# Will this change to a Trainium2 kernel pass its check?

The kernel runs 3 model parts in a row (loftr, citri, dsdec) on the 8 cores of one Trainium2 chip. It is written with Tile and Bass and kept as a source tree under src/, which a build step joins into one file. The check builds it, runs it in the instruction-level simulator with the race detector on, and compares the outputs with a reference. The source before the change passes.

## The change

~~~diff
--- a/src/common/consts.py
+++ b/src/common/consts.py
@@ -10,6 +10,10 @@
     nc.gpsimd.wait_ge(k.pool, n.pool + 1)
     nc.gpsimd.affine_select(out=a.ident[:], in_=a.ident[:], compare_op=OP.not_equal, fill=1.0, base=0, pattern=[[-1, 128]], channel_multiplier=1).then_inc(k.pool, 1)
     return n._replace(dve=n.dve + 6, pool=n.pool + 2)
+def warm(k, n):
+    k.nc.tensor.wait_ge(k.dve, 1)
+    for i in range(36):
+        k.nc.tensor.matmul(k.a.f32(3)[:, 0:128], k.a.ones5[:], k.a.ones5[:], start=True, stop=True)
 def edges(k, pid):
     table = np.ones((8, 128, 4), np.float32)
     own = np.zeros(256, np.float32)
--- a/src/loftr/load.py
+++ b/src/loftr/load.py
@@ -1,19 +1,27 @@
 import concourse.bass as bass
-from src.common import consts
+from src.common import consts, stream
 WK, WV, WQ, WO, WMUP, WMDOWN = range(6)
-def stream(k):
-    weights = ((k.a.wk, "w_k"), (k.a.wv, "w_v"), (k.a.wq, "w_q"), (k.a.wo, "w_o"), (k.a.wmup, "w_mup"), (k.a.wmdown, "w_mdown"))
-    return [(tile[:], k.ins["loftr_" + name].rearrange("(b p) c -> p b c", p=128), ()) for tile, name in weights]
-def rows(k):
-    x, pid = k.ins["loftr_x"], k.nc.scalar.partition_id()
+def weights(k, names):
+    tiles = dict(w_k=k.a.wk, w_v=k.a.wv, w_q=k.a.wq, w_o=k.a.wo, w_mup=k.a.wmup, w_mdown=k.a.wmdown)
+    return [(tiles[name][:], k.ins["loftr_" + name].rearrange("(b p) c -> p b c", p=128), ()) for name in names]
+def start(k):
+    a, ins = k.a, k.ins
+    x, pid = ins["loftr_x"], k.nc.scalar.partition_id()
     for at, tile, first, n in ((pid * 116 + 90, 0, 0, 128), ((pid * 12 + 91) % 96, 1, 0, 5), (pid * 12, 1, 5, 17), (pid * 32 + 1024, 1, 22, 32)):
-        k.nc.scalar.dma_start(out=k.a.x[first:first + n, tile, :], in_=x[bass.ds(at, n), :]).then_inc(k.small[5 + tile], 16)
+        k.nc.scalar.dma_start(out=a.x[first:first + n, tile, :], in_=x[bass.ds(at, n), :]).then_inc(k.small[5 + tile], 16)
     consts.edges(k, pid)
-def vectors(k):
-    a, ins = k.a, k.ins
-    consts.rows(k.nc.scalar, k.small[0], a.vr1, [ins["loftr_" + v] for v in ("g_a", "b_a", "g_m", "b_m", "b_mup", "b_mdown")])
-    for i, name in enumerate(("b_k", "b_v", "b_q", "b_o")):
-        k.nc.scalar.dma_start(out=a.brow[0:1, i, :], in_=ins["loftr_" + name].rearrange("(o c) -> o c", o=1)).then_inc(k.small[0], 16)
+    sp, sem = k.nc.sync, k.small[0]
+    def bias(i, name):
+        sp.dma_start(out=a.brow[0:1, i, :], in_=ins["loftr_" + name].rearrange("(o c) -> o c", o=1)).then_inc(sem, 16)
+    stream.run(k, WK, weights(k, ["w_k"]))
+    consts.rows(sp, sem, a.vr1, [ins["loftr_g_a"], ins["loftr_b_a"]])
+    bias(0, "b_k")
+    bias(1, "b_v")
+    stream.run(k, WV, weights(k, ["w_v"]))
+    bias(2, "b_q")
+    consts.rows(sp, sem, a.vr1[8:], [ins["loftr_" + v] for v in ("g_m", "b_m", "b_mup", "b_mdown")])
+    bias(3, "b_o")
+    stream.run(k, WQ, weights(k, ["w_q", "w_o", "w_mup", "w_mdown"]))
 def columns(k, n):
     k.nc.tensor.wait_ge(k.small[0], 160)
     k.nc.tensor.wait_ge(k.pool, 2)
--- a/src/loftr/norm.py
+++ b/src/loftr/norm.py
@@ -7,7 +7,6 @@
         nc.vector.bn_stats(out=a.st1[:m, t, :], in_=a.x[:m, t, :]).then_inc(k.dve, 1)
         nc.vector.wait_ge(k.dve, n.dve + 2 * t + 1)
         nc.vector.bn_aggr(out=a.mv1[:m, t, :], in_=a.st1[:m, t, :]).then_inc(k.dve, 1)
-    nc.scalar.preload_act_table_set("natural_log_exp_and_others")
     for t, (first, m) in enumerate(TILES):
         nc.scalar.wait_ge(k.dve, n.dve + 2 * t + 2)
         nc.scalar.activation(out=a.rs1[:m, t:t + 1], in_=a.mv1[:m, t, 1:2], func=AF.Ln, bias=a.eps[:m, 0:1]).then_inc(k.act, 1)
--- a/src/schedule.py
+++ b/src/schedule.py
@@ -17,11 +17,11 @@
 def first(k):
     with section(k, 0, "01234567", "ident ones5 ones10 ones11 onesrow eps edge x vr1 brow vc1 xh st1 mv1 rs1 hT neg ek kk vv qT sn sd wk wv wq wo wmup wmdown "
                  "wup wsq wex vr2 vr2b vc2 gl diag vr3 gc csb", (0, 4, "ssend")):
-        load.rows(k)
-        load.vectors(k)
-        stream.run(k, load.WK, load.stream(k))
+        load.start(k)
         stream.run(k, load2.WUP, load2.early(k))
+        k.nc.scalar.preload_act_table_set("natural_log_exp_and_others")
         n = consts.fixed(k, START)
+        consts.warm(k, n)
         load2.vectors(k)
         load3.vectors(k)
         n = load.columns(k, n)
~~~

## Review

The change moves DMA issue between queues, adds warm-up matmuls and moves a table preload. This look asks in what order src/schedule.py runs the first section and what follows it.

~~~text
$ cat -n src/schedule.py | sed -n '1,80p'
1	from src.citri import conv, ffn, gate
2	from src.citri import load as load2
3	from src.citri import norm as norm2
4	from src.citri import out as out2
5	from src.common import consts, exchange, softmax, stream
6	from src.common.kernel import CLOSERS, START, close
7	from src.dsdec import attend, cache, final, latent
8	from src.dsdec import ffn as ffn3
9	from src.dsdec import load as load3
10	from src.dsdec import query as query3
11	from src.dsdec.config import SCALE
12	from src.loftr import kv, load, mlp, norm, oproj, out, query, state
13	def section(k, i, banks, names, *ready):
14	    done = {(k.fin[i], CLOSERS): k.a.pick(names, banks)}
15	    done |= {(k.mark[m], value): k.a.pick(name, "") for m, value, name in ready}
16	    return k.tc.tile_critical(name=f"section{i}", done=done)
17	def first(k):
18	    with section(k, 0, "01234567", "ident ones5 ones10 ones11 onesrow eps edge x vr1 brow vc1 xh st1 mv1 rs1 hT neg ek kk vv qT sn sd wk wv wq wo wmup wmdown "
19	                 "wup wsq wex vr2 vr2b vc2 gl diag vr3 gc csb", (0, 4, "ssend")):
20	        load.rows(k)
21	        load.vectors(k)
22	        stream.run(k, load.WK, load.stream(k))
23	        stream.run(k, load2.WUP, load2.early(k))
24	        n = consts.fixed(k, START)
25	        load2.vectors(k)
26	        load3.vectors(k)
27	        n = load.columns(k, n)
28	        n = load2.taps(k, n)
29	        n = norm.run(k, n)
30	        n = kv.project(k, n)
31	        n = conv.diagonals(k, n, 0, 16)
32	        n = kv.activate(k, n)
33	        n = kv.state(k, n, k.mark[0])
34	        n = query.project(k, n)
35	        n = load2.columns(k, n)
36	        n = conv.diagonals(k, n, 16, 28)
37	        n = state.blank(k, n)
38	        close(k, n, k.fin[0])
39	    return n
40	def second(k, n):
41	    with section(k, 1, "01234567", "ident ones5 onesrow eps edge sall sn sd qT neg mixT x brow wo x1b mu1 c1 c1q rs2 h2 vc1 vc2 diag wmup hid1 wmdown wdown y0c y0o "
42	                 "vr3 vc3 csb cs turn"):
43	        n = load3.columns(k, n)
44	        n = conv.diagonals(k, n, 72, 88, pool=True)
45	        n = state.total(k, n)
46	        n = query.mix(k, n)
47	        q = n
48	        n = o = oproj.run(k, n)
49	        n = mlp.norm(k, n)
50	        n = u = mlp.up(k, n)
51	        n = load3.turn(k, n)
52	        n = conv.diagonals(k, n, 28, 72)
53	        n = mlp.down(k, n)
54	        stream.run(k, load2.WDOWN, load2.down(k, (q.pe, o.pe, u.pe, n.pe)))
55	        n = conv.edges(k, n)
56	        close(k, n, k.fin[1])
57	    return n
58	def third(k, n):
59	    with section(k, 2, "01234567", "ident eps diag y0c y0o y0r ub mu2 ones10 c2 c2q rs3 h3 vc2 wup hid2 wdown yT ysum ysb wsq wq3 wkv wuk wukT lat rot latT wuv wo3 qs qpad",
60	                 (1, 3, "e2s")):
61	        n = c = conv.run(k, n)
62	        n = t = out.turn(k, n)
63	        n = norm2.run(k, n, c.pe)
64	        n = load3.blank(k, n)
65	        n = u = ffn.up(k, n)
66	        stream.run(k, load3.WQ, load3.early(k))
67	        stream.run(k, load3.WUV, load3.middle(k, u.pe))
68	        n = out.copy(k, n, t.pe)
69	        n = ffn.down(k, n)
70	        n = gate.squeeze(k, n, k.mark[1])
71	        n = cache.keys(k, n)
72	        n = cache.latents(k, n, 0, ((3, 5, 7), (4, 6, 1)), ((k.act, n.act), (k.dve, n.dve)))
73	        close(k, n, k.fin[2])
74	    return n
75	def fourth(k, n):
76	    with section(k, 3, "01234567", "ident eps e2r sq sqb vc2 gl wex x3f x3 yT y0o y1T y1r x3q xg vc3 r3 r3c ones10 wq3 wkv qn qr turn wukT lat rot latT rotT wgate wupg",
77	                 (2, 1, "kvs"), (3, 2, "qs")):
78	        n = gate.excite(k, n)
79	        n = gate.forward(k, n)
80	        n = query3.norm(k, n)
~~~

The first section order was shown: loads, early citri stream, consts.fixed, vectors, columns, taps, norm. This look asks how consts.py increments k.dve in fixed, what value ones5 is written at, and how rows and edges issue their DMAs.

~~~text
$ cat -n src/common/consts.py | sed -n '1,60p'
1	import concourse.bass as bass
2	import numpy as np
3	from src.common.ops import AF, OP
4	from src.loftr.config import ROWS
5	def fixed(k, n):
6	    nc, a = k.nc, k.a
7	    for t, v in ((a.ones5[:], 1 / 512), (a.onesrow[:], 1.0), (a.eps[:, 0:1], 1e-5), (a.eps[:, 1:2], 1e-6), (a.ones10[:], 1 / 1024), (a.ones11[:], 1 / 2048)):
8	        nc.vector.memset(t, v).then_inc(k.dve, 1)
9	    nc.gpsimd.memset(a.ident[:], 0.0).then_inc(k.pool, 1)
10	    nc.gpsimd.wait_ge(k.pool, n.pool + 1)
11	    nc.gpsimd.affine_select(out=a.ident[:], in_=a.ident[:], compare_op=OP.not_equal, fill=1.0, base=0, pattern=[[-1, 128]], channel_multiplier=1).then_inc(k.pool, 1)
12	    return n._replace(dve=n.dve + 6, pool=n.pool + 2)
13	def edges(k, pid):
14	    table = np.ones((8, 128, 4), np.float32)
15	    own = np.zeros(256, np.float32)
16	    for first, count, before, after in ROWS:
17	        own[first + before:first + count - after] = 1
18	    table[:, :, 0], table[:, :, 1] = own[:128], own[128:]
19	    table[0, :, 2] = 0
20	    table[7, :, 3] = 0
21	    masks = k.nc.inline_tensor(table, name="masks")
22	    k.nc.scalar.dma_start(out=k.a.edge[:], in_=masks[bass.ds(pid, 1), :, :].rearrange("o p f -> (o p) f")).then_inc(k.small[4], 16)
23	def rows(engine, sem, tile, vectors):
24	    at = 0
25	    for v in vectors:
26	        flat = v.rearrange("(r c) -> r c", c=128) if len(v.shape) == 1 else v.rearrange("j (b c) -> (j b) c", c=128)
27	        engine.dma_start(out=tile[at:at + flat.shape[0], :], in_=flat).then_inc(sem, 16)
28	        at += flat.shape[0]
29	def turn(k, n, rows, count, bank, out):
30	    nc, a = k.nc, k.a
31	    nc.tensor.transpose(a.bf(bank)[:, 0:count], rows[0:count, :], a.ident[0:count, 0:count]).then_inc(k.pe, 1)
32	    nc.scalar.wait_ge(k.pe, n.pe + 1)
33	    nc.scalar.activation(out=out, in_=a.bf(bank)[:, 0:count], func=AF.Copy).then_inc(k.act, 1)
34	    return n._replace(pe=n.pe + 1, act=n.act + 1)
~~~

Fixed memsets ones5 first on the vector engine with a k.dve increment of 1, so warm waits for that write if START.dve is 0. This look asks which queue and semaphores stream.run uses and whether splitting its list changes an index.

~~~text
$ cat -n src/common/stream.py | sed -n '1,60p'
1	from src.common.kernel import RING
2	def run(k, first, loads):
3	    sp = k.nc.sync
4	    for i, (out, src, credits) in enumerate(loads, first):
5	        if i >= RING:
6	            sp.wait_ge(k.ring[i % RING], 16 * (i // RING))
7	        for sem, value in credits:
8	            sp.wait_ge(sem, value)
9	        sp.dma_start(out=out, in_=src).then_inc(k.ring[i % RING], 16)
10	    return first + len(loads)
11	def wait(engine, k, i):
12	    engine.wait_ge(k.ring[i % RING], 16 * (i // RING + 1))
~~~

Rows adds 16 to the given semaphore for each vector, and edges adds to k.small[4]. This look asks what START holds, how the semaphores are made, and what close does for each engine.

~~~text
$ cat -n src/common/kernel.py | sed -n '1,80p'
1	from collections import namedtuple
2	from src.common.arena import Arena
3	Counts = namedtuple("Counts", "pe act dve pool")
4	START = Counts(0, 0, 0, 0)
5	RING = 8
6	class Kernel:
7	    def __init__(self, tc, ins, outs):
8	        self.tc, self.nc, self.ins, self.outs = tc, tc.nc, ins, outs
9	        self.a = Arena(tc.nc)
10	        self.pe, self.act, self.dve, self.pool = (tc.alloc_semaphore(f"at_{n}") for n in Counts._fields)
11	        self.ring = [tc.alloc_semaphore(f"ring{i}") for i in range(RING)]
12	        self.small = [tc.alloc_semaphore(f"small{i}") for i in range(8)]
13	        self.fin = [tc.alloc_semaphore(f"fin{i}") for i in range(9)]
14	        self.mark = [tc.alloc_semaphore(f"mark{i}") for i in range(8)]
15	def close(k, n, fin):
16	    nc = k.nc
17	    for engine, sem, count in ((nc.tensor, k.pe, n.pe), (nc.scalar, k.act, n.act), (nc.vector, k.dve, n.dve), (nc.gpsimd, k.pool, n.pool)):
18	        engine.wait_ge(sem, count)
19	        engine.nop().then_inc(fin, 1)
20	CLOSERS = 4
~~~

START holds zero in all four counts, and stream.run puts load i on k.ring[i % 8] through the sync engine, so w_k to w_mdown keep indices 0 to 5. The semaphore k.small[0] now has its increments on the sync queue between the weight loads. This look asks which lines of src wait on or increment any k.small semaphore.

~~~text
$ grep -rnE 'k\.small\[' src
src/citri/load.py:12:    consts.rows(k.nc.gpsimd, k.small[1], k.a.vr2, [k.ins["citri_taps0"]])
src/citri/load.py:13:    consts.rows(k.nc.gpsimd, k.small[2], k.a.vr2b, [k.ins["citri_" + v] for v in ("g_a0", "b_a0", "b_up0", "b_down0", "b_sq0", "b_ex0", "ls0")])
src/citri/load.py:15:    k.nc.tensor.wait_ge(k.small[1], 16)
src/citri/load.py:18:    k.nc.tensor.wait_ge(k.small[2], 112)
src/schedule.py:98:        n = latent.run(k, n, k.small[7])
src/schedule.py:114:        n = attend.context(k, n, k.small[7])
src/common/consts.py:22:    k.nc.scalar.dma_start(out=k.a.edge[:], in_=masks[bass.ds(pid, 1), :, :].rearrange("o p f -> (o p) f")).then_inc(k.small[4], 16)
src/loftr/norm.py:6:        nc.vector.wait_ge(k.small[5 + t], (16, 48)[t])
src/loftr/kv.py:23:    nc.vector.wait_ge(k.small[4], 16)
src/loftr/kv.py:24:    nc.scalar.wait_ge(k.small[4], 16)
src/loftr/load.py:10:        k.nc.scalar.dma_start(out=k.a.x[first:first + n, tile, :], in_=x[bass.ds(at, n), :]).then_inc(k.small[5 + tile], 16)
src/loftr/load.py:14:    consts.rows(k.nc.scalar, k.small[0], a.vr1, [ins["loftr_" + v] for v in ("g_a", "b_a", "g_m", "b_m", "b_mup", "b_mdown")])
src/loftr/load.py:16:        k.nc.scalar.dma_start(out=a.brow[0:1, i, :], in_=ins["loftr_" + name].rearrange("(o c) -> o c", o=1)).then_inc(k.small[0], 16)
src/loftr/load.py:18:    k.nc.tensor.wait_ge(k.small[0], 160)
src/dsdec/load.py:6:    consts.rows(pool, k.small[3], a.vr3, [ins["dsdec_g_a"], ins["dsdec_g_m"]])
src/dsdec/load.py:7:    pool.dma_start(out=a.gc[:], in_=ins["dsdec_g_c"].rearrange("(o c) -> o c", o=1).broadcast_to([6, 512])).then_inc(k.small[3], 16)
src/dsdec/load.py:10:            pool.dma_start(out=a.csb[32 * h:32 * h + 32, i:i + 1], in_=ins[name].rearrange("o c -> c o")).then_inc(k.small[3], 16)
src/dsdec/load.py:12:    k.nc.tensor.wait_ge(k.small[3], 112)
src/dsdec/load.py:20:    nc.vector.wait_ge(k.small[3], 112)
~~~

k.small[0] has ten increments of 16 and one wait at 160, so its total is unchanged. Hazards now named: warm's unsignalled rewrites of bank 3, the new sync queue order, the vr1[8:] slice, and the table preload. This look asks how norm.run waits on x, vc1 and k.dve and which banks it writes.

~~~text
$ cat -n src/loftr/norm.py | sed -n '1,50p'
1	from src.common.ops import AF, OP
2	from src.loftr.config import NP, TILES, VEC
3	def run(k, n):
4	    nc, a = k.nc, k.a
5	    for t, (first, m) in enumerate(TILES):
6	        nc.vector.wait_ge(k.small[5 + t], (16, 48)[t])
7	        nc.vector.bn_stats(out=a.st1[:m, t, :], in_=a.x[:m, t, :]).then_inc(k.dve, 1)
8	        nc.vector.wait_ge(k.dve, n.dve + 2 * t + 1)
9	        nc.vector.bn_aggr(out=a.mv1[:m, t, :], in_=a.st1[:m, t, :]).then_inc(k.dve, 1)
10	    nc.scalar.preload_act_table_set("natural_log_exp_and_others")
11	    for t, (first, m) in enumerate(TILES):
12	        nc.scalar.wait_ge(k.dve, n.dve + 2 * t + 2)
13	        nc.scalar.activation(out=a.rs1[:m, t:t + 1], in_=a.mv1[:m, t, 1:2], func=AF.Ln, bias=a.eps[:m, 0:1]).then_inc(k.act, 1)
14	        nc.scalar.wait_ge(k.act, n.act + 2 * t + 1)
15	        nc.scalar.activation(out=a.rs1[:m, t:t + 1], in_=a.rs1[:m, t:t + 1], func=AF.Exp, scale=-0.5).then_inc(k.act, 1)
16	        nc.vector.wait_ge(k.act, n.act + 2 * t + 2)
17	        nc.vector.tensor_scalar(a.xh[:m, t, :], a.x[:m, t, :], a.mv1[:m, t, 0:1], a.rs1[:m, t:t + 1], OP.subtract, OP.mult).then_inc(k.dve, 1)
18	        nc.tensor.wait_ge(k.dve, n.dve + 5 + t)
19	        for b in range(4):
20	            at = (b % 2) * NP + first
21	            ins = nc.tensor.transpose(a.bf(b // 2)[:, at:at + m], a.xh[:m, t, b * 128:b * 128 + 128], a.ident[:m, :m])
22	        ins.then_inc(k.pe, 1)
23	    g, s = VEC["g_a"], VEC["b_a"]
24	    nc.scalar.wait_ge(k.pe, n.pe + 2)
25	    nc.vector.wait_ge(k.pe, n.pe + 2)
26	    nc.vector.wait_ge(k.act, n.act)
27	    for b in range(4):
28	        src = a.bf(b // 2)[:, (b % 2) * NP:(b % 2) * NP + NP]
29	        if b < 2:
30	            nc.scalar.activation(out=a.hT[:, b, :], in_=src, func=AF.Identity, scale=a.vc1[:, g + b:g + b + 1], bias=a.vc1[:, s + b:s + b + 1]).then_inc(k.act, 1)
31	        else:
32	            nc.vector.tensor_scalar(a.hT[:, b, :], src, a.vc1[:, g + b:g + b + 1], a.vc1[:, s + b:s + b + 1], OP.mult, OP.add).then_inc(k.dve, 1)
33	    return n._replace(pe=n.pe + 2, act=n.act + 6, dve=n.dve + 8)
~~~

This look asks which banks kv.project, kv.activate and kv.state write, what those matmuls wait for, and which brow rows and weight ring slots they read.

~~~text
$ cat -n src/loftr/kv.py | sed -n '1,70p'
1	from src.common import stream
2	from src.common.ops import AF, OP
3	from src.loftr.config import TILES
4	from src.loftr.load import WK, WV
5	def project(k, n):
6	    nc, a = k.nc, k.a
7	    nc.tensor.wait_ge(k.dve, 2)
8	    for i, (w, load, row, bank) in enumerate(((a.wk, WK, 0, 2), (a.wv, WV, 1, 4))):
9	        for t, (first, m) in enumerate(TILES):
10	            out = a.f32(bank + t)[:m, :]
11	            nc.tensor.matmul(out, a.onesrow[0:1, 0:m], a.brow[0:1, row, :], start=True, stop=False)
12	            if i == t == 0:
13	                nc.tensor.wait_ge(k.act, n.act)
14	                nc.tensor.wait_ge(k.dve, n.dve)
15	            if t == 0:
16	                stream.wait(nc.tensor, k, load)
17	            for b in range(4):
18	                ins = nc.tensor.matmul(out, a.hT[:, b, first:first + m], w[:, b, :], start=False, stop=b == 3)
19	            ins.then_inc(k.pe, 1)
20	    return n._replace(pe=n.pe + 4)
21	def activate(k, n):
22	    nc, a = k.nc, k.a
23	    nc.vector.wait_ge(k.small[4], 16)
24	    nc.scalar.wait_ge(k.small[4], 16)
25	    for t, (first, m) in enumerate(TILES):
26	        nc.vector.tensor_copy(a.vv[:m, t, :, 64:65], a.edge[:m, t:t + 1].unsqueeze(1).broadcast_to([m, 4, 1])).then_inc(k.dve, 1)
27	    for t, (first, m) in enumerate(TILES):
28	        nc.vector.wait_ge(k.pe, n.pe - 3 + t)
29	        nc.vector.tensor_scalar(a.neg[:m, t, :], a.f32(2 + t)[:m, :], 0.0, None, OP.min).then_inc(k.dve, 1)
30	    for t, (first, m) in enumerate(TILES):
31	        p = a.f32(2 + t)[:m, :]
32	        nc.scalar.wait_ge(k.dve, n.dve + 3 + t)
33	        nc.scalar.activation(out=a.ek[:m, t, :], in_=a.neg[:m, t, :], func=AF.Exp).then_inc(k.act, 1)
34	        nc.vector.wait_ge(k.act, n.act + 3 * t + 1)
35	        nc.vector.scalar_tensor_tensor(a.kk[:m, t, :], p, 0.0, a.ek[:m, t, :], OP.max, OP.add).then_inc(k.dve, 1)
36	        v = a.f32(4 + t)[:m, :].rearrange("p (g c) -> p g c", g=4)
37	        mask = a.edge[:m, t:t + 1]
38	        nc.scalar.wait_ge(k.pe, n.pe - 1 + t)
39	        nc.scalar.activation(out=a.vv[:m, t, :, 0:64], in_=v[:, :, 0:64], func=AF.Copy, scale=mask).then_inc(k.act, 1)
40	        nc.scalar.activation(out=a.vv[:m, t, :, 65:129], in_=v[:, :, 64:128], func=AF.Copy, scale=mask).then_inc(k.act, 1)
41	    return n._replace(act=n.act + 6, dve=n.dve + 6)
42	def state(k, n, mark):
43	    nc, a = k.nc, k.a
44	    nc.tensor.wait_ge(k.dve, n.dve)
45	    nc.tensor.wait_ge(k.act, n.act)
46	    for h in range(2):
47	        for g in (2 * h, 2 * h + 1):
48	            out = a.f32(h)[:, (g % 2) * 129:(g % 2) * 129 + 129]
49	            for t, (first, m) in enumerate(TILES):
50	                ins = nc.tensor.matmul(out, a.kk[:m, t, g * 128:g * 128 + 128], a.vv[:m, t, g, :], start=t == 0, stop=t == 1)
51	        ins.then_inc(k.pe, 1)
52	        p = a.f32(h)[:, 0:258].rearrange("p (g c) -> p g c", g=2)
53	        nc.scalar.wait_ge(k.pe, n.pe + h + 1)
54	        nc.scalar.activation(out=a.ssend[0:64, 2 * h:2 * h + 2, :], in_=p[0:64, :, 0:65], func=AF.Copy).then_inc(mark, 1)
55	        nc.vector.wait_ge(k.pe, n.pe + h + 1)
56	        nc.vector.tensor_copy(a.ssend[64:128, 2 * h:2 * h + 2, :], p[64:128, :, 64:129]).then_inc(mark, 1)
57	    return n._replace(pe=n.pe + 2)
~~~

Kv shows the first vector read of bank 3 behind a k.pe wait on project's own matmul. This look asks which loads src/citri/load.py issues on which queue in early, vectors and taps.

~~~text
$ cat -n src/citri/load.py | sed -n '1,50p'
1	from src.common import consts, stream
2	WUP, WSQ, WEX, WDOWN = 6, 10, 11, 12
3	PIECES = ((0, 6), (6, 8), (8, 12), (12, 16))
4	def early(k):
5	    a, up = k.a, k.ins["citri_w_up0"].rearrange("(b p) c -> p b c", p=128)
6	    return [(a.wup[:, 2 * i:2 * i + 2, :], up[:, 2 * i:2 * i + 2, :], ()) for i in range(4)] + [
7	        (a.wsq[:], k.ins["citri_w_sq0"].rearrange("(b p) c -> p b c", p=128), ()), (a.wex[:], k.ins["citri_w_ex0"][:, :], ())]
8	def down(k, counts):
9	    src = k.ins["citri_w_down0"].rearrange("(b p) c -> p b c", p=128)
10	    return [(k.a.wdown[:, lo:hi, :], src[:, lo:hi, :], ((k.pe, at),)) for (lo, hi), at in zip(PIECES, counts)]
11	def vectors(k):
12	    consts.rows(k.nc.gpsimd, k.small[1], k.a.vr2, [k.ins["citri_taps0"]])
13	    consts.rows(k.nc.gpsimd, k.small[2], k.a.vr2b, [k.ins["citri_" + v] for v in ("g_a0", "b_a0", "b_up0", "b_down0", "b_sq0", "b_ex0", "ls0")])
14	def taps(k, n):
15	    k.nc.tensor.wait_ge(k.small[1], 16)
16	    return consts.turn(k, n, k.a.vr2, 88, 6, k.a.vc2[:, 0:88])
17	def columns(k, n):
18	    k.nc.tensor.wait_ge(k.small[2], 112)
19	    n = consts.turn(k, n, k.a.vr2b, 57, 2, k.a.vc2[:, 88:145])
20	    k.nc.scalar.wait_ge(k.act, n.act)
21	    k.nc.scalar.mul(k.a.gl[:, 0, :], k.a.vc2[:, 137:145], 0.5).then_inc(k.act, 1)
22	    return n._replace(act=n.act + 1)
~~~

This look asks which lines of the docs name a race or program order, so that the ordering rule for one engine, which decides warm's 36 rewrites of bank 3 without a k.pe increment, can be opened next.

~~~text
$ grep -rnE '[Rr]ace (detect|check)|race-detect|races? (with|between|on)|in program order|same engine' docs
(library or docs, not printed)
~~~

The grep in docs pointed to memories/02-psum.md lines 189 to 210, with ordered matmuls in lines 206 to 210. This look asks whether matmuls on one engine that overwrite the same bank are ordered, and what the bank rule says of another engine.

~~~text
$ cat -n docs/trainium-docs/memories/02-psum.md | sed -n '180,222p'
(library or docs, not printed)
~~~

This look asks which lines of src touch ones5, brow, vr1 or the removed names load.rows, load.vectors and load.stream, so that a later overwrite or a stale caller would show.

~~~text
$ grep -rnE 'a\.(ones5|brow|vr1)|load\.(rows|vectors|stream|start)|f32\(3|bank \+ t|[^a-z]warm|VEC =|stream\.run' src
src/citri/config.py:6:VEC = dict(taps=0, g_a=88, b_a=96, b_up=104, b_down=120, b_sq=128, b_ex=129, ls=137)
src/schedule.py:20:        load.rows(k)
src/schedule.py:21:        load.vectors(k)
src/schedule.py:22:        stream.run(k, load.WK, load.stream(k))
src/schedule.py:23:        stream.run(k, load2.WUP, load2.early(k))
src/schedule.py:54:        stream.run(k, load2.WDOWN, load2.down(k, (q.pe, o.pe, u.pe, n.pe)))
src/schedule.py:66:        stream.run(k, load3.WQ, load3.early(k))
src/schedule.py:67:        stream.run(k, load3.WUV, load3.middle(k, u.pe))
src/schedule.py:82:        stream.run(k, load3.WGATE, load3.late(k))
src/schedule.py:93:        stream.run(k, load3.WDOWN, load3.down(k, q.pe))
src/common/consts.py:7:    for t, v in ((a.ones5[:], 1 / 512), (a.onesrow[:], 1.0), (a.eps[:, 0:1], 1e-5), (a.eps[:, 1:2], 1e-6), (a.ones10[:], 1 / 1024), (a.ones11[:], 1 / 2048)):
src/loftr/query.py:11:            nc.tensor.matmul(out, a.brow[0:1, 2, b * 128:b * 128 + 128], a.onesrow[0:1, 0:NP], start=True, stop=False)
src/loftr/query.py:36:        nc.scalar.activation(out=a.neg[:, h, 0:2 * NP], in_=a.f32(3 + h)[:, 0:2 * NP], func=AF.Identity, bias=a.eps[:, 1:2]).then_inc(k.act, 1)
src/loftr/config.py:6:VEC = dict(g_a=0, b_a=4, g_m=8, b_m=12, b_mup=16, b_mdown=24)
src/loftr/kv.py:10:            out = a.f32(bank + t)[:m, :]
src/loftr/kv.py:11:            nc.tensor.matmul(out, a.onesrow[0:1, 0:m], a.brow[0:1, row, :], start=True, stop=False)
src/loftr/mlp.py:15:    n = norms.mean(k, n, a.ones5[:], 7, NP, [a.x1b[:, b, :] for b in range(4)], a.mu1[:])
src/loftr/mlp.py:18:    n = norms.deviation(k, n, a.ones5[:], 0, NP, [(a.c1q[:, b, :], n.act - 1 + b // 2) for b in range(4)], a.eps[:, 0:1], a.rs2[:])
src/loftr/load.py:14:    consts.rows(k.nc.scalar, k.small[0], a.vr1, [ins["loftr_" + v] for v in ("g_a", "b_a", "g_m", "b_m", "b_mup", "b_mdown")])
src/loftr/load.py:16:        k.nc.scalar.dma_start(out=a.brow[0:1, i, :], in_=ins["loftr_" + name].rearrange("(o c) -> o c", o=1)).then_inc(k.small[0], 16)
src/loftr/load.py:20:    return consts.turn(k, n, k.a.vr1, 28, 7, k.a.vc1[:, 0:28])
src/loftr/oproj.py:13:        add(b, a.brow[0:1, 3, c], a.onesrow[0:1, 0:NP])
src/dsdec/query.py:18:        ins = nc.tensor.matmul(a.f32(3)[0:48, 0:1], a.x3q[:, b, :], a.ones10[:, 0:1], start=b == 0, stop=b == 7)
src/dsdec/query.py:20:    for i, (out, src, m) in enumerate(((a.r3[:], a.f32(2)[:, 0:48], 128), (a.r3c[:], a.f32(3)[0:48, 0:1], 48))):
src/dsdec/config.py:6:VEC = dict(g_a=0, g_m=16)
~~~

Ones5, vr1 and brow have no later writer in that list, no stale load.rows, vectors or stream call stands outside the replaced lines, VEC starts g_m at 8, and columns turns into bank 7. The PSUM page warns of row tiles: this look asks whether query.project in src/loftr/query.py already follows a K=128 matmul by a one-row bias matmul in the same bank, the pattern warm and project form in bank 3.

~~~text
$ cat -n src/loftr/query.py | sed -n '1,30p'
1	from src.common import stream
2	from src.common.ops import AF, OP
3	from src.loftr.config import NP
4	from src.loftr.load import WQ
5	def project(k, n):
6	    nc, a = k.nc, k.a
7	    stream.wait(nc.tensor, k, WQ)
8	    for h in range(2):
9	        for b in (2 * h, 2 * h + 1):
10	            out = a.f32(6 + h)[:, (b % 2) * NP:(b % 2) * NP + NP]
11	            nc.tensor.matmul(out, a.brow[0:1, 2, b * 128:b * 128 + 128], a.onesrow[0:1, 0:NP], start=True, stop=False)
12	            for i in range(4):
13	                ins = nc.tensor.matmul(out, a.wq[:, i, b * 128:b * 128 + 128], a.hT[:, i, :], start=False, stop=i == 3)
14	        ins.then_inc(k.pe, 1)
15	    for h in range(2):
16	        nc.vector.wait_ge(k.pe, n.pe + h + 1)
17	        nc.vector.tensor_scalar(a.neg[:, h, 0:2 * NP], a.f32(6 + h)[:, 0:2 * NP], 0.0, None, OP.min).then_inc(k.dve, 1)
18	    for h in range(2):
19	        ek = a.ek[:, h, 0:2 * NP]
20	        nc.scalar.wait_ge(k.dve, n.dve + h + 1)
21	        nc.scalar.activation(out=ek, in_=a.neg[:, h, 0:2 * NP], func=AF.Exp).then_inc(k.act, 1)
22	        nc.vector.wait_ge(k.act, n.act + h + 1)
23	        nc.vector.scalar_tensor_tensor(a.qT[:, 2 * h:2 * h + 2, :].rearrange("p b c -> p (b c)"), a.f32(6 + h)[:, 0:2 * NP], 0.0, ek, OP.max, OP.add).then_inc(k.dve, 1)
24	    return n._replace(pe=n.pe + 2, act=n.act + 2, dve=n.dve + 4)
25	def mix(k, n):
26	    nc, a = k.nc, k.a
27	    for h in range(2):
28	        for i, (w, bank) in enumerate(((a.sd, 3), (a.sn, 1))):
29	            if h == 0:
30	                nc.tensor.wait_ge(k.act, n.act - 1 + i)
~~~

Query.project lines 10 to 13 already follow a full-height matmul by a one-row start matmul in the same bank without a wait. vr1[8:] stays likely rather than closed.

## Verdict

1. The change moves ten small loads from the scalar to the sync queue among the weight loads, adds 36 warm matmuls into bank 3, and moves the table preload ahead of columns.
2. Count: k.small[0] gets (2 + 4) rows + 4 biases = 10 increments of 16. Its one wait, in load.columns, asks 160, so every load must land. The tensor engine passes it before project reads brow.
3. Ring: w_k to w_mdown keep indices 0 to 5, in order, and early starts at 6. The first ring wait is at index 8, on k.ring[0] at 16, met by w_k, which was issued earlier with no credit. No cycle.
4. Placement: vr1[8:] matches VEC g_m=8, the rows after g_a and b_a; likely sound.
5. Warm input: k.dve starts at 0 and its first increment is the ones5 memset, so the wait at 1 covers the read.
6. Bank 3, the weightiest risk: warm does not signal. The PSUM page has matmuls start and finish in the order of the program, but for matmuls on different tiles it leaves open whether their PSUM writes keep that order. Columns, taps and norm use banks 7, 6, 0 and 1; project starts bank 3 afresh, and the vector read waits for project's own k.pe count. Query.project already has a tall-then-one-row sequence in one bank.
7. Outcome: passes; the row-tile rule of the detector itself was not read.

Forecast: passes.

## The check

~~~text
tile_stack_loftr_citri_dsdec.py: 34 modules, 1314 lines
Relative error of output 0 in the simulator: 2.847e-03
Relative error of output 1 in the simulator: 3.370e-03
Relative error of output 2 in the simulator: 4.746e-03
1 passed
~~~

## What the pass rests on

The changed kernel passed, with relative errors of 2.847e-03, 3.370e-03 and 4.746e-03. The choice falls on warm's wait on k.dve, the one guard of its new read of ones5. This look asks which library or stub lines name the uninitialized-read check.

~~~text
$ grep -rnE 'uninitialized|potentially conflicting|RaceCondition' lib/concourse
(library or docs, not printed)
~~~

This look asks for the exact line of the wait in the changed src/common/consts.py and whether another k.dve wait stands in that file.

~~~text
$ grep -rnE 'wait_ge|matmul|memset' src/common/consts.py
8:        nc.vector.memset(t, v).then_inc(k.dve, 1)
9:    nc.gpsimd.memset(a.ident[:], 0.0).then_inc(k.pool, 1)
10:    nc.gpsimd.wait_ge(k.pool, n.pool + 1)
14:    k.nc.tensor.wait_ge(k.dve, 1)
16:        k.nc.tensor.matmul(k.a.f32(3)[:, 0:128], k.a.ones5[:], k.a.ones5[:], start=True, stop=True)
36:    nc.scalar.wait_ge(k.pe, n.pe + 1)
~~~

Only one line of consts.py, line 14, waits on k.dve; the uninitialized check is a simulator option and RaceCondition a separate class. The grep pointed to race_detector.pyi line 141. This look asks when the detector reports, during execution or afterwards.

~~~text
$ cat -n lib/concourse/race_detector.pyi | sed -n '95,160p'
(library or docs, not printed)
~~~

This trial takes away warm's wait, whose other side is the ones5 memset in fixed. It is to find out which check reports the loss, if any does.

Line 14 of src/common/consts.py guards the new read of ones5 by the warm matmuls on the tensor engine. The writer is the first vector memset in fixed, line 8, which raises k.dve from 0 to 1. No other wait that the kernel issues stands on the tensor engine before warm in the first section. Without the wait the two engines start with nothing between them, so the first matmul likely reads ones5 before it is written; if the memset lands first, the detector should still find the pair unordered.

~~~diff
--- a/src/common/consts.py
+++ b/src/common/consts.py
@@ -11,7 +11,6 @@
     nc.gpsimd.affine_select(out=a.ident[:], in_=a.ident[:], compare_op=OP.not_equal, fill=1.0, base=0, pattern=[[-1, 128]], channel_multiplier=1).then_inc(k.pool, 1)
     return n._replace(dve=n.dve + 6, pool=n.pool + 2)
 def warm(k, n):
-    k.nc.tensor.wait_ge(k.dve, 1)
     for i in range(36):
         k.nc.tensor.matmul(k.a.f32(3)[:, 0:128], k.a.ones5[:], k.a.ones5[:], start=True, stop=True)
 def edges(k, pid):
~~~

The run likely stops on the first warm matmul with an uninitialized read of ones5; if the memset comes first in simulated time, a RaceCondition between that memset and the matmul.

~~~text
tile_stack_loftr_citri_dsdec.py: 34 modules, 1313 lines
E   concourse.bass_interp.WorkerRaceCondition: Worker process crashed during simulation: 1 (exit code 1), 3 (exit code 1), 4 (exit code 1), 5 (exit code 1), 6 (exit code 1), 7 (exit code 1), 8 (exit code 1)
E   Worker 1 raised bass_rust.RaceCondition: Single-core race (core 0)
E   READ(timed_kernel/ones5_95) without proper synchronization with prior op WRITE(timed_kernel/ones5_95) which is DVE instruction #1, but this READ is only synchronized with DVE instructions through #0.
E   Prior Instruction I-254 : DVE Memset out=[dt.bfloat16@timed_kernel/ones5_95_set:[[128, 128], [1, 128]]] mode=Const constant=15104  update:S[at_dve]++1 layer=timed_kernel
E   Current Instruction I-265 :  PE Matmult out=[dt.float32@bank3_set:[[512, 128], [1, 128]]] in=[dt.bfloat16@timed_kernel/ones5_95_set:[[128, 128], [1, 128]], dt.bfloat16@timed_kernel/ones5_95_set:[[128, 128], [1, 128]]] start_tensor_calc=True stop_tensor_calc=True tile_size=(128, 128) tile_position=(0, 0)  layer=timed_kernel
E   Prior WRITE AP: PhysicalAccessPattern(ap=[[128, 128], [1, 128]], offset=0, dtype=dt.bfloat16, dynamic_ap_info=None, memref='timed_kernel/ones5_95', memsetref='timed_kernel/ones5_95_set', shape_register=None, bass_ap=None)
E   Current READ AP: PhysicalAccessPattern(ap=[[128, 128], [1, 128]], offset=0, dtype=dt.bfloat16, dynamic_ap_info=None, memref='timed_kernel/ones5_95', memsetref='timed_kernel/ones5_95_set', shape_register=None, bass_ap=None)
E   Shadow view of prior WRITE:6
E   Shadow view of current READ:6
E   Prior Instruction Traceback:
E     File "test_sim_stack_loftr_citri_dsdec.py", line 1161, in test_tile_stack_loftr_citri_dsdec
E       _rtest()
E     File "test_sim_stack_loftr_citri_dsdec.py", line 867, in test_tile_stack_loftr_citri_dsdec
E       _ret = tile_stack_loftr_citri_dsdec_kernel(tc, ins, outs)
E     File "src/main.py:8, in tile_stack_loftr_citri_dsdec_kernel
E       schedule__run(common_kernel__Kernel(tc, ins, outs))
E     File "src/schedule.py:119, in schedule__run
E       n = schedule__first(k)
E     File "src/schedule.py:23, in schedule__first
E       n = common_consts__fixed(k, common_kernel__START)
E     File "src/common/consts.py:8, in common_consts__fixed
E       nc.vector.memset(t, v).then_inc(k.dve, 1)
E   Current Instruction Traceback:
E     File "test_sim_stack_loftr_citri_dsdec.py", line 1161, in test_tile_stack_loftr_citri_dsdec
E       _rtest()
E     File "test_sim_stack_loftr_citri_dsdec.py", line 867, in test_tile_stack_loftr_citri_dsdec
E       _ret = tile_stack_loftr_citri_dsdec_kernel(tc, ins, outs)
E     File "src/main.py:8, in tile_stack_loftr_citri_dsdec_kernel
E       schedule__run(common_kernel__Kernel(tc, ins, outs))
E     File "src/schedule.py:119, in schedule__run
E       n = schedule__first(k)
E     File "src/schedule.py:24, in schedule__first
E       common_consts__warm(k, n)
E     File "src/common/consts.py:15, in common_consts__warm
E       k.nc.tensor.matmul(k.a.f32(3)[:, 0:128], k.a.ones5[:], k.a.ones5[:], start=True, stop=True)
E   caused by RuntimeError: in instruction I-265: OpDebugInfo(OpDebugInfoData { op_name: None, tensorizer_id: None, filename: Some("tile_stack_loftr_citri_dsdec.py"), lineno: Some(204), bass_funcname: Some("common_consts__warm"), kernel_name: Some("test_tile_stack_loftr_citri_dsdec:timed_kernel"), 
E   (The other workers' errors are in this exception's `raised`, and on stderr.)
1 failed
~~~

## Why

The change passed with warm in src/common/consts.py making the tensor engine wait for k.dve at 1, the count that the vector memset of ones5 in fixed raises. With that wait removed, worker 1 raised RaceCondition: a warm matmul's read of ones5 was synchronized with DVE instructions only through #0, and the memset is #1. The runs do not isolate the other moves: the ten small loads on the sync queue, warm's writes to bank 3, and the table preload.

The try's forecast put an uninitialized read first; worker 1's printed error was its second option, the race with the memset.

To carry away: matmuls reading a memset constant held where the tensor engine first waited for the memset's count, as in kv.project with k.dve at 2 for onesrow, and warm without its wait failed.

Read before the verdict: src/schedule.py:1-80, src/common/consts.py:1-60, src/common/stream.py:1-60, src/common/kernel.py:1-80, src/loftr/norm.py:1-50, src/loftr/kv.py:1-70, src/citri/load.py:1-50, docs/trainium-docs/memories/02-psum.md:180-222, src/loftr/query.py:1-30.
